# Will this change to a Trainium2 kernel pass its check?

The kernel runs 3 model parts in a row (sdxl, openelm, qwen317) on the 8 cores of one Trainium2 chip. It is written with Tile and Bass and kept as a source tree under src/, which a build step joins into one file. The check builds it, runs it in the instruction-level simulator with the race detector on, and compares the outputs with a reference. The source before the change passes.

## The change

~~~diff
--- a/src/common/exchange.py
+++ b/src/common/exchange.py
@@ -18,9 +18,11 @@
             s.pool.wait(s.pool, s.pool.did(s.pool.eng.memset(k.t["mark"][:], 0.0)))
         s.finished(s.pool, "mark")
 @contextmanager
-def around(k, groups, stream=None, output=None):
+def around(k, groups, stream=None, output=None, marks=(0, 0)):
     received = [ap for _, acquire in groups for ap in acquire] + ([output[0][:]] if output else [])
-    with k.tc.collective(replica_groups=ALL, shared_outs=received, sems=len(groups) + bool(output), stream=stream) as cc:
+    with k.tc.collective(replica_groups=ALL, shared_outs=received, sems=len(groups) + 3, stream=stream) as cc:
+        if marks[0]:
+            mark(k, marks[0], (cc, cc.sems[-2]))
         if output:
             to_rank_zero(k, cc, [(cc.sems[-1], *output)])
         left = list(zip(cc.sems, groups))
@@ -30,6 +32,8 @@
         yield send_next
         while left:
             send_next()
+        if marks[1]:
+            mark(k, marks[1], (cc, cc.sems[-3]))
 def all_gather(k, pairs, delay=0, output=None):
     with k.tc.collective(replica_groups=ALL, shared_outs=[dst for dst, _ in pairs] + ([output[0][:]] if output else []), sems=len(pairs) + 2) as cc:
         gather(k, cc, cc.sems[1:], pairs, delay)
--- a/src/openelm/ffn.py
+++ b/src/openelm/ffn.py
@@ -50,7 +50,7 @@
 def exchange(k):
     t = k.t
     return around(k, pieces_to_owners([(t["e_rsRa"], [(0, t["e_rsS0"])]), (t["e_rsRb"], [(0, t["e_rsS1a"]), (768, t["e_rsS1b"])])]), stream="sums",
-                  output=(t["y0R"], t["y0"]))
+                  output=(t["y0R"], t["y0"]), marks=(12, 8))
 def total(s):
     t, pe = s.k.t, s.pe
     p = t.bank("q_intake", "sums")[:, 0:384]
--- a/src/schedule.py
+++ b/src/schedule.py
@@ -37,29 +37,29 @@
         with cross.exchange(k) as exchange:
             rows.first(k)
             exchange.rows()
-            stream.go("up0", got=["h2Ra", "h2Rb"], behind=True)
+            stream.go("up0", "down0", got=["h2Ra", "h2Rb"], behind=True)
             cross.run(k)
             exchange.sums()
-            stream.go("up1", sent=["coS0", "coS1"], got=["coR0", "coR1"])
+            stream.go("up1", "down1", sent=["coS0", "coS1"], got=["coR0", "coR1"])
             rows.last(k)
             exchange.gather()
             setup.burst(k, "small_tables", k.pool, tables.small_loads(k))
-            stream.go("down0", "down1", "e_qkv", "e_wo0", "e_wo1", "e_gate", sent=["h3Sa"])
+            stream.go("down2", "down3", "e_qkv", "e_wo0", "e_wo1", "e_wo2", "e_gate", sent=["h3Sa"])
             ffn.run(k)
             exchange.hidden_sums()
-            stream.go("e_wo2", *q("gate", 0, 1), sent=["rsS0", "rsS1", "rsS2", "rsS3a", "rsS3b"])
+            stream.go(*q("gate", 0, 2), sent=["rsS0", "rsS1", "rsS2", "rsS3a", "rsS3b"])
             hand_over.run(k)
             exchange.keys()
-            stream.go("e_up", "e_down", *q("gate", 1, 2), sent=["e_kvS"])
+            stream.go("e_up", "e_down", *q("gate", 2, 3), behind=True)
             e_attn.run(k)
             exchange.next_gather()
         with e_ffn.exchange(k):
-            stream.go(*q("gate", 2, 8), *q("up", 0, 1), sent=["e_hSa", "e_hSb"])
+            stream.go(*q("gate", 3, 8), *q("up", 0, 4), behind=True)
             e_ffn.run(k)
-        stream.go(*q("up", 1, 3), sent=["e_rsS0", "e_rsS1a", "e_rsS1b"])
+        stream.go(*q("up", 4, 7), behind=True)
         q_intake.run(k)
         q_ffn.gather(k)
-        stream.go(*q("up", 3, 8), *q("down", 0, 4), behind=True)
+        stream.go(*q("up", 7, 8), *q("down", 0, 4), behind=True)
         q_intake.store_out(k)
         q_ffn.run(k)
         q_ffn.exchange(k)
--- a/src/sdxl/cross.py
+++ b/src/sdxl/cross.py
@@ -142,11 +142,12 @@
             issue(self.cc, recv, sends, acquire)
     def keys(self):
         issue(self.cc, self.cc.sems[7], *e_qkv.sends(self.k))
+        mark(self.k, 6, (self.cc, self.cc.sems[10]))
     def next_gather(self):
         gather(self.k, self.cc, self.cc.sems[8:10], e_ffn.rows(self.k), block=False)
 @contextmanager
 def exchange(k):
     names = "h2Ra", "h2Rb", "coR0", "coR1", "h3Ra", "h3Rb", "h3Rc", "rsRa", "rsRb", "kvR", "e_hRa", "e_hRb"
-    with beside(k, [k.t[n][:] for n in names], 10) as cc:
+    with beside(k, [k.t[n][:] for n in names], 11) as cc:
         yield Exchange(k, cc)
 
--- a/src/sdxl/loads.py
+++ b/src/sdxl/loads.py
@@ -17,7 +17,7 @@
         dst, w = t["s_w" + n[0]], tiles(ins["sdxl_w_" + n])
         for i, (a, b) in enumerate(((0, 7), (7, 10))):
             out[f"{n}{i}"] = [(dst, dst[:, a:b, :], w[:, a:b, :])]
-    for i, load in enumerate(in_columns(t["s_wdn"], t["s_wdn"][:], tiles(ins["sdxl_w_down"]))):
+    for i, load in enumerate(in_columns(t["s_wdn"], t["s_wdn"][:], tiles(ins["sdxl_w_down"]), 4)):
         out[f"down{i}"] = [load]
     return out
 
~~~

## Review

The change adds marks to around and cross.keys, moves stream loads earlier and splits the SDXL down load into four. The first question is what mark, issue, gather and collective semaphores do in src/common/exchange.py.

~~~text
$ cat -n src/common/exchange.py | sed -n '1,80p'
1	from contextlib import contextmanager
2	from concourse.tile import TO_THE_HBM_SIBLING
3	from src.common.order import section
4	from src.common.peers import arms, route
5	ALL = [list(range(8))]
6	def issue(cc, recv, sends, acquire, block=False):
7	    inc = 0
8	    for dst, src, kind, pattern, sizes in sends:
9	        inc += cc.remote_dma_broadcast_einops(dst, src, remote_sem=recv, sizes=sizes or None, **{kind: pattern})
10	    cc.wait_inc(recv, inc, acquire=acquire, block_collective=block)
11	def mark(k, delay=1, pair=None):
12	    if pair:
13	        cc, sem = pair
14	        cc.remote_sem_update_broadcast(sem, signals=TO_THE_HBM_SIBLING)
15	        cc.wait_inc(sem, 1, block_collective=True)
16	    with section(k, "mark") as s:
17	        for _ in range(delay):
18	            s.pool.wait(s.pool, s.pool.did(s.pool.eng.memset(k.t["mark"][:], 0.0)))
19	        s.finished(s.pool, "mark")
20	@contextmanager
21	def around(k, groups, stream=None, output=None):
22	    received = [ap for _, acquire in groups for ap in acquire] + ([output[0][:]] if output else [])
23	    with k.tc.collective(replica_groups=ALL, shared_outs=received, sems=len(groups) + bool(output), stream=stream) as cc:
24	        if output:
25	            to_rank_zero(k, cc, [(cc.sems[-1], *output)])
26	        left = list(zip(cc.sems, groups))
27	        def send_next():
28	            recv, (sends, acquire) = left.pop(0)
29	            issue(cc, recv, sends, acquire)
30	        yield send_next
31	        while left:
32	            send_next()
33	def all_gather(k, pairs, delay=0, output=None):
34	    with k.tc.collective(replica_groups=ALL, shared_outs=[dst for dst, _ in pairs] + ([output[0][:]] if output else []), sems=len(pairs) + 2) as cc:
35	        gather(k, cc, cc.sems[1:], pairs, delay)
36	        if output:
37	            to_rank_zero(k, cc, [(cc.sems[0], *output)])
38	def gather(k, cc, sems, pairs, delay=0, block=True):
39	    counts = [cc.remote_dma_broadcast_einops(dst, src, remote_sem=recv, repeat="R p f -> S p R f") for recv, (dst, src) in zip(sems, pairs)]
40	    if delay:
41	        mark(k, delay, (cc, sems[-1]))
42	    for recv, count, (dst, _) in zip(sems, counts, pairs):
43	        cc.wait_inc(recv, count, acquire=[dst], block_collective=block)
44	def to_rank_zero(k, cc, sends, own=True):
45	    for rank, arm in arms(k):
46	        if rank:
47	            for recv, dst, src in sends:
48	                cc.remote_dma(dst[:, rank, :], src[:], remote_sem=recv, **route(arm, rank, 0)[0])
49	        else:
50	            cc.wait_entry_barrier(synchronizes=[])
51	            for recv, dst, _ in sends:
52	                cc.wait_inc(recv, sum(route(arm, 0, r)[1] for r in range(1, 8)), acquire=[dst[:, 0 if own else 1:8, :]])
53	def to_owners(dst, src):
54	    return dst, src[:], "rearrange", "R (S t) f -> S (R t) f", {}
55	def pieces_to_owners(pieces):
56	    return [([to_owners(dst[:, a:a + src.shape[-1]], src) for a, src in parts], [dst[:]]) for dst, parts in pieces]
57	def to_sibling(k, cc, sems, pairs, own=None):
58	    for rank, arm in arms(k):
59	        keywords, engines = route(arm, rank, rank ^ 1)
60	        sends = own[1](rank ^ 1) if own else []
61	        for dst, src in sends:
62	            cc.remote_dma(dst, src, remote_sem=sems[-1], **keywords)
63	        shared = len(sems) == 1
64	        for recv, (dst, src) in zip(sems * (len(pairs) if shared else 1), pairs):
65	            cc.remote_dma(dst[:], src[:], remote_sem=recv, **keywords)
66	        if own:
67	            cc.wait_inc(sems[-1], engines * len(sends), acquire=[own[0][:]])
68	        if shared:
69	            cc.wait_inc(sems[0], engines * len(pairs), acquire=[dst[:] for dst, _ in pairs])
70	        else:
71	            for recv, (dst, _) in zip(sems, pairs):
72	                cc.wait_inc(recv, engines, acquire=[dst[:]])
73	@contextmanager
74	def beside(k, received, n):
75	    with k.tc.collective(replica_groups=ALL, shared_outs=received, sems=n, stream="siblings", alternate_barrier_sems=True) as cc:
76	        yield cc
~~~

The printed lines show that mark, if given a pair, signals the HBM sibling and waits for one increment with block_collective set, and that in either case it then runs memsets on the pool engine; around puts its group semaphores first. The next question is how stream.go calls, sections and collectives are ordered in src/schedule.py.

~~~text
$ cat -n src/schedule.py | sed -n '1,80p'
1	from src.common import consts, setup
2	from src.common.order import section
3	from src.common.stream import Stream
4	from src.openelm import attn as e_attn, ffn as e_ffn, hand_over, loads as e_loads, plan as e_plan, tables
5	from src.qwen317 import ffn as q_ffn, intake as q_intake, loads as q_loads, plan as q_plan
6	from src.sdxl import attn, cross, cross_kv, ffn, loads as s_loads, plan as s_plan, qkv, rows
7	STEPS = ["setup", "s_self", "s_ckv", "s_mix", "s_oproj", "s_cq", "s_rows", "s_ag", "s_ffn", "s_rs", "e_in", "e_kv", "e_attn", "e_ag", "e_ffn", "e_rs",
8	         "q_in", "q_ag", "q_ffn", "q_rs", "q_sum", "end"]
9	def plan(k):
10	    for table in (consts.REGIONS, s_plan.REGIONS, e_plan.REGIONS, q_plan.REGIONS):
11	        k.t.place_all(table)
12	    for table in (s_plan.BANKS, e_plan.BANKS, q_plan.BANKS):
13	        k.t.plan_banks(table)
14	    return Stream(k, s_loads.loads(k) | e_loads.loads(k) | q_loads.loads(k))
15	def q(what, a, b):
16	    return [f"q_{what}{i}" for i in range(a, b)]
17	def run(k):
18	    stream = plan(k)
19	    with k.tc.manual_schedule():
20	        setup.load_first(k)
21	        stream.go("x", "qkv")
22	        with section(k, "constants") as s:
23	            consts.make(s)
24	        stream.go("ckv", "wo")
25	        setup.load_rows(k)
26	        stream.go("wcq", "wco")
27	        qkv.run(k)
28	        qkv.exchange(k)
29	        with attn.exchange(k) as send_next:
30	            setup.load(k)
31	            attn.run(k)
32	            send_next()
33	            with section(k, "sums") as s:
34	                consts.make_sums(s)
35	        stream.go("gate0", "gate1", sent=["opS0a", "opS0b", "opS0c", "opS1a", "opS1b", "ckvS"])
36	        cross_kv.halves(k)
37	        with cross.exchange(k) as exchange:
38	            rows.first(k)
39	            exchange.rows()
40	            stream.go("up0", got=["h2Ra", "h2Rb"], behind=True)
41	            cross.run(k)
42	            exchange.sums()
43	            stream.go("up1", sent=["coS0", "coS1"], got=["coR0", "coR1"])
44	            rows.last(k)
45	            exchange.gather()
46	            setup.burst(k, "small_tables", k.pool, tables.small_loads(k))
47	            stream.go("down0", "down1", "e_qkv", "e_wo0", "e_wo1", "e_gate", sent=["h3Sa"])
48	            ffn.run(k)
49	            exchange.hidden_sums()
50	            stream.go("e_wo2", *q("gate", 0, 1), sent=["rsS0", "rsS1", "rsS2", "rsS3a", "rsS3b"])
51	            hand_over.run(k)
52	            exchange.keys()
53	            stream.go("e_up", "e_down", *q("gate", 1, 2), sent=["e_kvS"])
54	            e_attn.run(k)
55	            exchange.next_gather()
56	        with e_ffn.exchange(k):
57	            stream.go(*q("gate", 2, 8), *q("up", 0, 1), sent=["e_hSa", "e_hSb"])
58	            e_ffn.run(k)
59	        stream.go(*q("up", 1, 3), sent=["e_rsS0", "e_rsS1a", "e_rsS1b"])
60	        q_intake.run(k)
61	        q_ffn.gather(k)
62	        stream.go(*q("up", 3, 8), *q("down", 0, 4), behind=True)
63	        q_intake.store_out(k)
64	        q_ffn.run(k)
65	        q_ffn.exchange(k)
66	        q_ffn.store_out(k)
~~~

The schedule lines show the order of the calls in run. The next question is what a stream.go in src/common/stream.py does with sent and got.

~~~text
$ cat -n src/common/stream.py | sed -n '1,70p'
1	RING = 6
2	def tiles(w, p=128):
3	    return w.rearrange("(k p) n -> p k n", p=p)
4	def runs(w, groups, tiles):
5	    return w.rearrange("(g p j) n -> p g j n", g=groups, j=tiles)
6	def in_columns(tensor, part, source, n=2):
7	    width = source.shape[-1] // n
8	    return [(tensor, part[..., width * i:width * i + width], source[..., width * i:width * i + width]) for i in range(n)]
9	class Stream:
10	    def __init__(self, k, loads):
11	        self.k, self.loads, self.i = k, loads, 0
12	        self.sems = [k.tc.alloc_semaphore(f"stream{i}") for i in range(RING)]
13	    def issue(self, done, steps):
14	        sp, counts = self.k.sp, [0] * RING
15	        for step in steps:
16	            for tensor, part, source in self.loads[step]:
17	                r = self.i % RING
18	                if counts[r]:
19	                    sp.wait_ge(self.sems[r], counts[r])
20	                sp.dma_start(out=part, in_=source).then_inc(self.sems[r], 16)
21	                counts[r] += 16
22	                done.setdefault((self.sems[r], counts[r]), []).append(tensor[:])
23	                self.i += 1
24	    def go(self, *steps, sent=(), got=(), behind=False):
25	        got = (*got, *["mark"] * behind)
26	        k, done = self.k, {}
27	        with k.tc.tile_critical(name="stream_" + steps[0], done=done):
28	            for name in sent:
29	                k.sp.clobber_nop([k.sp.lower_ap(k.t[name][:])])
30	            for name in got:
31	                k.sp.keepalive_nop([k.sp.lower_ap(k.t[name][:])])
32	            self.issue(done, steps)
33	            next(iter(done.values())).extend(k.t[name][:] for name in (*sent, *got))
~~~

The schedule places marked loads inside the cross and e_ffn collectives. The next question is where cross.Exchange puts its mark and which semaphores each method uses.

~~~text
$ cat -n src/sdxl/cross.py | sed -n '85,152p'
85	    for i in (2, 3):
86	        pe.wait(*q[i - 2])
87	        q.append(g.queries(i, dve))
88	    s.ready(pe, pe.n, t["s_wcq"])
89	    for i in (2, 3, 1):
90	        g.scores(i, q[i])
91	    warm(s, 5, "cross")
92	    for i in (2, 3):
93	        g.maxima(i)
94	        g.exponentials(i)
95	    g.turn(0, g.normalize(0))
96	    warm(s, 3, "cross")
97	    g.maxima(1)
98	    g.exponentials(1)
99	    for i in (2, 3):
100	        g.turn(i, g.normalize(i))
101	    put = {2: g.put(2, dve), 3: g.put(3, act)}
102	    theirs = g.mix(2, put[2], dve), g.mix(3, put[3], act)
103	    put[0] = g.put(0, act)
104	    normed = g.normalize(1)
105	    pair, mix, w = t.pair_of("cross", "theirs"), (lambda i: t["cmT"][:, i, :]), (lambda i: t["s_wco"][:, i % BLOCKS, :])
106	    for each in theirs:
107	        pe.wait(*each)
108	    def send(b, lane):
109	        n = project(s, pair, mix, w, range(BLOCKS, 2 * BLOCKS), banks=(b,))[0]
110	        s.ready(lane, lane.take(pe, n, t[f"coS{b}"][:], pair[:, b, 0:320]), t[f"coS{b}"])
111	    send(0, act)
112	    g.turn(1, normed)
113	    put[1] = g.put(1, dve)
114	    own = [g.mix(0, put[0], act)]
115	    send(1, dve)
116	    own.append(g.mix(1, put[1], act))
117	    for each, part in zip(own, (range(0, 3), range(3, 5))):
118	        pe.wait(*each)
119	        project(s, t.pair_of("cross", "next"), mix, w, part, first=False, last=False)
120	def run(k):
121	    t, others = k.t, (k.pair[0], k.pair[1], k.pair[3])
122	    with section(k, "cross") as s:
123	        s.early(s.act, t["cqT"][:, 0, 0:1], t["cP"][:, 0, 0:1], t["stc"][:, 10:11], t["c_xn"][:, 0:1])
124	        s.early(s.dve, t["cqT"][:, 3, 0:1], t["stc"][:, 0:1], t["c_xn"][:, 1:2])
125	        attend(s)
126	        s.finished(s.pe, "h2Ra", "h2Rb", "ckT", "cqT", "cP", "cPT", "cmT", "cvH", "s_wco", "ident", *k.pair)
127	        s.seal(s.act, s.dve)
128	        s.finished(s.act, "stc", "cP", "cPT", "cmT", "cqT", "c_xn", "epsc", *others)
129	        s.finished(s.dve, "stc", "cP", "cPT", "cmT", "cqT", "c_xn", *others)
130	class Exchange:
131	    def __init__(self, k, cc):
132	        self.k, self.cc = k, cc
133	    def rows(self):
134	        to_sibling(self.k, self.cc, self.cc.sems[0:1], [(self.k.t["h2R" + x], self.k.t["h2S" + x]) for x in "ab"])
135	        mark(self.k)
136	    def sums(self):
137	        to_sibling(self.k, self.cc, self.cc.sems[1:2], [(self.k.t[f"coR{b}"], self.k.t[f"coS{b}"]) for b in range(2)])
138	    def gather(self):
139	        gather(self.k, self.cc, self.cc.sems[2:5], ffn.rows(self.k))
140	    def hidden_sums(self):
141	        for recv, (sends, acquire) in zip(self.cc.sems[5:7], ffn.sums(self.k)):
142	            issue(self.cc, recv, sends, acquire)
143	    def keys(self):
144	        issue(self.cc, self.cc.sems[7], *e_qkv.sends(self.k))
145	    def next_gather(self):
146	        gather(self.k, self.cc, self.cc.sems[8:10], e_ffn.rows(self.k), block=False)
147	@contextmanager
148	def exchange(k):
149	    names = "h2Ra", "h2Rb", "coR0", "coR1", "h3Ra", "h3Rb", "h3Rc", "rsRa", "rsRb", "kvR", "e_hRa", "e_hRb"
150	    with beside(k, [k.t[n][:] for n in names], 10) as cc:
151	        yield Exchange(k, cc)
~~~

The SDXL loads now split down into four pieces. The next question is what loads names.

~~~text
$ cat -n src/sdxl/loads.py | sed -n '1,40p'
1	from src.common.stream import in_columns, runs, tiles
2	from src.sdxl.config import KT_MEM
3	from src.sdxl.cross_kv import RUN
4	def loads(k):
5	    t, ins = k.t, k.ins
6	    out = {"x": [(t[f"x{j}"], t[f"x{j}"][:, :], ins["sdxl_x"][128 * j:128 * j + 128, :]) for j in range(2)]}
7	    out["qkv"] = [(t["s_w" + n], t["s_w" + n][:].rearrange("p (g j) n -> p g j n", j=2), runs(ins["sdxl_w_" + n], 5, 2)) for n in "kvq"]
8	    out["ckv"] = [(t["mem"], t["mem"][:], ins["sdxl_mem"][:, :])]
9	    out["ckv"] += [(t["s_wckv"], t["s_wckv"][:, i].rearrange("p (g j) n -> p g j n", j=RUN), runs(ins[n], KT_MEM // RUN, RUN))
10	                   for i, n in enumerate(("sdxl_w_ck", "sdxl_w_cv"))]
11	    wo, dst = ins["sdxl_w_o"], t["s_wo"]
12	    out["wo"] = [(dst, dst[:, 0:2, :], tiles(wo[0:256, :])), (dst, dst[0:64, 2, :], wo[256:320, :])]
13	    for n, cuts in (("cq", (0, 5, 10)), ("co", (0, 3, 5))):
14	        w, dst = tiles(ins["sdxl_w_" + n]), t["s_w" + n]
15	        out["w" + n] = [(dst, dst[:, a:b, :], w[:, a:b, :]) for a, b in zip(cuts, cuts[1:])]
16	    for n in ("gate", "up"):
17	        dst, w = t["s_w" + n[0]], tiles(ins["sdxl_w_" + n])
18	        for i, (a, b) in enumerate(((0, 7), (7, 10))):
19	            out[f"{n}{i}"] = [(dst, dst[:, a:b, :], w[:, a:b, :])]
20	    for i, load in enumerate(in_columns(t["s_wdn"], t["s_wdn"][:], tiles(ins["sdxl_w_down"]))):
21	        out[f"down{i}"] = [load]
22	    return out
~~~

Whether two live tiles share bytes depends on placement. The next question is what the SDXL regions are, with their offsets and the phases they live in.

~~~text
$ cat -n src/sdxl/plan.py | sed -n '1,80p'
1	from src.common.arena import F32, BF16
2	BANKS = {
3	    "ln1": [("turned", (0, 1, 2), ()), ("vectors", (7,), ()), ("spare", (6,), ())],
4	    "qkv": [("spare", (6,), ()), ("k", (4, 5), ()), ("v", (7, 0), ()), ("q", (1, 2), ()), ("last", (3,), ()), ("mem", (4, 5), ("k",))],
5	    "attn": [("scores", (0, 1), ()), ("turned", (2, 3), ()), ("mixed", (4, 4, 4), ()), ("spare", (7,), ()), ("product", (6,), ()),
6	             ("out0", (5, 7, 6), ("product", "spare")), ("out1", (0, 1, 3, 2), ("scores", "turned")), ("idle", (4,), ("mixed",))],
7	    "rows": [("sums", (0, 1), ()), ("spread", (2, 3, 4, 5), ()), ("small", (2,), ("spread",)),
8	             ("keys_turned", (7,), ()), ("turned", (3, 2, 7), ("spread", "small", "keys_turned")), ("next", (4, 5), ("spread",)), ("spare", (6,), ())],
9	    "cross": [("next", (4, 5), ()), ("queries", (6, 7, 6, 7), ()), ("scores", (0, 1, 2, 3), ()), ("spare", (7,), ("queries",)),
10	              ("turned", (0, 1, 2, 3), ("scores",)), ("mixed", (6, 7, 6, 7), ("queries", "spare")), ("theirs", (2, 3), ("turned",))],
11	    "ffn": [("spare", (7,), ()), ("vectors", (6,), ()), ("ring", tuple(range(8)), ("spare", "vectors"))],
12	}
13	REGIONS = [
14	    ("s_wq", 0, [128, 10, 320], BF16, "setup", "s_self"),
15	    ("s_wk", 6400, [128, 10, 320], BF16, "setup", "s_self"),
16	    ("s_wv", 12800, [128, 10, 320], BF16, "setup", "s_self"),
17	    ("s_wckv", 19200, [128, 2, 16, 160], BF16, "setup", "s_self"),
18	    ("s_wo", 29440, [128, 3, 1280], BF16, "setup", "s_self"),
19	    *((f"opS0{c}", 47360 + 1024 * i, [128, n], BF16, "s_self", "s_mix") for i, (c, n) in enumerate(zip("abc", (512, 512, 256)))),
20	    *((f"opS1{c}", 49920 + 1280 * i, [128, 640], BF16, "s_self", "s_mix") for i, c in enumerate("ab")),
21	    ("s_wcq", 60160, [128, 10, 640], BF16, "setup", "s_rows"),
22	    ("s_wco", 72960, [128, 5, 1280], BF16, "setup", "s_rows"),
23	    ("s_wg", 0, [128, 10, 640], BF16, "s_mix", "s_ffn"),
24	    ("s_wu", 12800, [128, 10, 640], BF16, "s_mix", "s_ffn"),
25	    ("s_wdn", 111360, [128, 5, 1280], BF16, "s_mix", "s_ffn"),
26	    ("stl", 105088, [128, 20], F32, "s_rows", "s_rows"),
27	    ("resid", 133376, [128, 640], F32, "s_oproj", "end"),
28	    ("rows7", 135936, [128, 640], BF16, "setup", "e_in"),
29	    ("norm4", 25600, [128, 4, 640], BF16, "s_rows", "s_rows"),
30	    ("xg", 105472, [128, 640], F32, "s_rows", "s_rows"),
31	    *((f"opR{m}", 37120 + 2560 * m, [128, 1280], BF16, "s_self", "s_oproj") for m in range(2)),
32	    ("ckvR", 141312, [128, 8, 320], BF16, "s_self", "s_mix"),
33	    *((f"h3R{c}", a, [128, 8, 128 * n], BF16, "s_oproj", "s_ffn") for c, a, n in (("a", 146432, 1), ("b", 148480, 2), ("c", 152576, 2))),
34	    ("rsRa", 156672, [128, 3840], BF16, "s_oproj", "e_in"),
35	    ("rsRb", 164352, [128, 1280], BF16, "s_oproj", "e_in"),
36	    ("y0R", 166912, [128, 8, 640], BF16, "s_oproj", "end"),
37	    *((f"x{j}", 156672 + 2560 * j, [128, 1280], BF16, "setup", "s_self") for j in range(2)),
38	    *((f"xn{j}", 161792 + 2560 * j, [128, 1280], BF16, "s_self", "s_self") for j in range(2)),
39	    ("st1", 132608, [128, 64], F32, "s_self", "s_self"),
40	    ("st2", 132864, [128, 30], F32, "s_self", "s_self"),
41	    ("hT", 177152, [128, 10, 256], BF16, "s_self", "s_self"),
42	    *((name, a, [128, 2, 256], BF16, "s_self", "s_self") for name, a in (("qT", 187392), ("kTo", 188928), ("kTr", 190464))),
43	    *((name, a, [64, 256], BF16, "s_self", "s_self") for name, a in (("qT2", 188416), ("kTo2", 189952), ("kTr2", 191488))),
44	    ("vo", 192000, [128, 2, 320], BF16, "s_self", "s_self"),
45	    ("vr", 193280, [128, 2, 320], BF16, "s_self", "s_self"),
46	    ("P", 194560, [128, 4, 512], BF16, "s_self", "s_self"),
47	    ("PT", 198656, [128, 3, 4, 256], BF16, "s_self", "s_self"),
48	    ("mixS", 52480, [128, 3, 256], BF16, "setup", "s_self"),
49	    ("xr", 204800, [128, 640], BF16, "setup", "s_oproj"),
50	    ("mem", 111360, [128, 2048], BF16, "setup", "s_self"),
51	    ("memT", 115456, [128, 16, 128], BF16, "s_self", "s_self"),
52	    ("ckvS", 138752, [128, 320], BF16, "s_self", "s_mix"),
53	    ("ckT", 92160 + 1280, [128, 5, 128], BF16, "s_rows", "s_rows"),
54	    ("c_xn", 94720, [128, 640], BF16, "s_rows", "s_rows"),
55	    *((f"{n}H", 90880 + 1280 * i, [128, 640], BF16, "s_oproj", "s_rows") for i, n in enumerate(("ck", "cv"))),
56	    *((f"h2{x}a", 85760 + 1280 * i, [128, 2, 3, 64], BF16, "s_rows", "s_rows") for i, x in enumerate("SR")),
57	    *((f"h2{x}b", 86528 + 1280 * i, [128, 2, 2, 64], BF16, "s_rows", "s_rows") for i, x in enumerate("SR")),
58	    *((f"co{x}{b}", 88320 + 640 * (2 * i + b), [128, 320], BF16, "s_rows", "s_rows") for i, x in enumerate("SR") for b in range(2)),
59	    ("cqT", 96000, [128, 10, 64], BF16, "s_rows", "s_rows"),
60	    ("cmT", 97280, [128, 10, 64], BF16, "s_rows", "s_rows"),
61	    ("cP", 98560, [128, 10, 128], BF16, "s_rows", "s_rows"),
62	    ("cPT", 101120, [128, 10, 128], BF16, "s_rows", "s_rows"),
63	    ("stc", 103680, [128, 32], F32, "s_rows", "s_rows"),
64	    ("f_xn", 103808, [128, 640], BF16, "s_rows", "s_rows"),
65	    *((f"h3S{c}", a, [128, 2, n, 64], BF16, "s_rows", "s_ag") for c, a, n in (("a", 139776, 1), ("b", 140032, 2), ("c", 140544, 2))),
66	    ("hid", 187392, [128, 5, 512], BF16, "s_ffn", "s_ffn"),
67	    ("gel", 192512, [128, 2, 512], BF16, "s_ffn", "s_ffn"),
68	    *((f"rsS{m}", 194560 + 2560 * m, [128, 1280], BF16, "s_ffn", "s_rs") for m in range(3)),
69	    *((f"rsS3{c}", 202240 + 1280 * i, [128, 640], BF16, "s_ffn", "s_rs") for i, c in enumerate("ab")),
70	    ("y0", 204800, [128, 640], BF16, "e_in", "end"),
71	]
~~~

The moved loads also write OpenELM tiles. The next question is what the OpenELM regions are, with their offsets and the phases they live in.

~~~text
$ cat -n src/openelm/plan.py | sed -n '1,80p'
1	from src.common.arena import F32, BF16
2	BANKS = {
3	    "e_in": [("picked", (0,), ()), ("small", (1,), ()), ("turned", (2,), ()), ("spare", (3,), ()), ("products", (4, 5), ()), ("sums", (6, 7), ()),
4	             ("kv_turned", (1,), ("small",)), ("q_turned", (2,), ("turned",))],
5	    "e_attn": [("scores", (0, 1, 2), ()), ("spare", (5,), ()), ("turned", (3, 4, 5), ("spare",)), ("values", (6,), ()), ("sums", (7,), ()),
6	               ("mixed", (6, 0, 3), ("values", "scores", "turned")), ("small", (1,), ("scores",)), ("rows_turned", (2,), ("scores",))],
7	    "e_ffn": [("picked", (7,), ()), ("spare", (6,), ()), ("ring", tuple(range(7)), ("spare",))],
8	}
9	REGIONS = [
10	    ("e_wq", 25600, [128, 12, 768], BF16, "s_ag", "e_in"),
11	    ("e_wkv", 44032, [128, 2, 12, 192], BF16, "s_ag", "e_in"),
12	    ("e_wo", 53248, [128, 6, 1536], BF16, "s_ag", "e_attn"),
13	    ("e_wg", 71680, [128, 12, 448], BF16, "s_ag", "e_ffn"),
14	    ("e_wu", 82432, [128, 12, 448], BF16, "s_rs", "e_ffn"),
15	    ("e_wdn", 93184, [128, 4, 1536], BF16, "s_ag", "e_ffn"),
16	    ("e_tab", 207360, [96, 2, 5, 64], F32, "s_ffn", "e_in"),
17	    ("e_mask", 209920, [128, 256], BF16, "s_ffn", "e_attn"),
18	    ("e_cs", 210688, [96, 2, 32], BF16, "s_ag", "s_ffn"),
19	    ("e_g", 210816, [96, 2, 64], BF16, "s_ag", "s_ffn"),
20	    ("e_iq", 211072, [128, 1], F32, "s_ag", "s_ffn"),
21	    ("e_ik", 206080, [128, 256], BF16, "s_ffn", "s_ffn"),
22	    ("kvR", 125952, [128, 8, 3, 32], BF16, "s_oproj", "e_attn"),
23	    ("e_hRa", 127488, [128, 8, 128], BF16, "s_oproj", "e_ffn"),
24	    ("e_hRb", 141312, [128, 8, 256], BF16, "s_oproj", "e_ffn"),
25	    ("e_rsRa", 156672, [128, 1536], BF16, "e_rs", "q_in"),
26	    ("e_rsRb", 159744, [128, 1536], BF16, "e_rs", "q_in"),
27	    ("y1R", 61440, [128, 8, 384], BF16, "e_ffn", "end"),
28	    ("ste", 132352, [128, 32], F32, "e_in", "q_in"),
29	    ("rows_bf", 177152, [128, 512], BF16, "e_in", "q_in"),
30	    ("squares", 193536, [128, 512], BF16, "e_in", "q_in"),
31	    ("diag", 211392, [128, 128], BF16, "e_in", "q_in"),
32	    ("e_hT", 178176, [128, 12, 32], BF16, "e_in", "e_in"),
33	    ("e_q5", 179200, [96, 5, 64], F32, "e_in", "e_in"),
34	    ("e_qr", 186880, [96, 5, 64], F32, "e_in", "e_in"),
35	    ("e_tmp", 180480, [96, 2, 5, 64], F32, "e_in", "e_in"),
36	    ("e_rot", 183040, [96, 6, 64], BF16, "e_in", "e_in"),
37	    ("e_kvS", 183808, [128, 96], BF16, "e_in", "e_kv"),
38	    ("e_qT", 184064, [64, 3, 128], BF16, "e_in", "e_attn"),
39	    ("e_v", 184832, [128, 3, 2, 64], BF16, "e_attn", "e_attn"),
40	    ("e_P", 185600, [128, 3, 256], BF16, "e_attn", "e_attn"),
41	    ("e_sq", 185600, [96, 5, 64], F32, "e_in", "e_in"),
42	    ("e_PT", 187392, [128, 3, 2, 128], BF16, "e_attn", "e_attn"),
43	    ("e_mT", 188928, [128, 6, 32], BF16, "e_attn", "e_attn"),
44	    ("e_hSa", 189440, [128, 4, 32], BF16, "e_attn", "e_ag"),
45	    ("e_hSb", 189696, [128, 8, 32], BF16, "e_attn", "e_ag"),
46	    ("e_hid", 190208, [128, 4, 256], BF16, "e_ffn", "e_ffn"),
47	    ("e_sil", 192512, [128, 2, 256], BF16, "e_ffn", "e_ffn"),
48	    ("e_rsS0", 194560, [128, 1536], BF16, "e_ffn", "e_rs"),
49	    *((f"e_rsS1{c}", 197632 + 1536 * i, [128, 768], BF16, "e_ffn", "e_rs") for i, c in enumerate("ab")),
50	    ("y1", 200704, [128, 384], BF16, "q_in", "end"),
51	]
~~~

The moved loads also write Qwen gate and up tiles earlier. The next question is what the Qwen regions are, with their offsets and the phases they live in.

~~~text
$ cat -n src/qwen317/plan.py | sed -n '1,80p'
1	from src.common.arena import F32, BF16
2	BANKS = {
3	    "q_intake": [("sums", (0,), ()), ("small", (3,), ()), ("turned", (4,), ()), ("spare", (5,), ())],
4	    "q_ffn": [("gated", (0, 1, 2, 3), ()), ("turned", (4, 5), ()), ("spare", (7,), ()), ("down", (6, 7, 0, 1), ("gated", "spare"))],
5	    "q_sum": [("sums", (2, 3), ()), ("spare", (4,), ())],
6	}
7	REGIONS = [
8	    *((f"q_wg{i}", 3072 * i, [128, 2, 768], BF16, "s_rs", "q_ffn") for i in range(8)),
9	    *((f"q_wu{i}", 24576 + 3072 * i, [128, 2, 768], BF16, "e_ag", "q_ffn") for i in range(8)),
10	    *((f"q_wdn{a}", 105472 + 12288 * a, [128, 3, 2048], BF16, "e_rs", "q_ffn") for a in range(2)),
11	    ("pickQ", 211136, [128, 64], F32, "s_ffn", "q_sum"),
12	    ("q_hR", 147456, [128, 8, 192], BF16, "q_ag", "q_ffn"),
13	    ("q_rsR", 156672, [128, 2048], BF16, "q_rs", "q_sum"),
14	    ("y2R", 53248, [64, 8, 512], BF16, "q_ffn", "end"),
15	    ("q_hS", 178176, [128, 12, 16], BF16, "q_in", "q_ag"),
16	    ("q_hT", 179200, [128, 16, 128], BF16, "q_ffn", "q_ffn"),
17	    ("q_sil", 183296, [128, 2, 384], BF16, "q_ffn", "q_ffn"),
18	    ("q_hn", 184832, [128, 768], BF16, "q_ffn", "q_ffn"),
19	    ("q_hid", 187392, [128, 6, 128], BF16, "q_ffn", "q_ffn"),
20	    *((f"q_rsS{n}", 194560 + 1024 * n, [128, 512], BF16, "q_ffn", "q_rs") for n in range(4)),
21	]
~~~

Regions: q_wu0 to q_wu6 lie over e_wq at 25600, and q_wu6 also over e_wkv at 44032, both ending in e_in. Open hazards: old readers of those bytes, more semaphores than the pool has, an engine cycle through mark. Which lib files define the collective?

~~~text
$ grep -rnE 'def (collective|remote_sem_update_broadcast|wait_inc|wait_entry_barrier|clobber_nop|keepalive_nop|tile_critical)\b|alternate_barrier_sems|block_collective|shared_outs' lib/concourse
(library or docs, not printed)
~~~

The grep pointed to lib/concourse/tile.py from line 607 for collectives: for a slot of sems, not a kept semaphore, the marker that wait_inc leaves is by default not executed itself; if block_collective=True is passed, Pool executes a wait on that slot. The plans import from src/common/arena.py. This read asks how places over the same bytes with first and last phases are treated.

~~~text
$ cat -n src/common/arena.py | sed -n '1,50p'
1	from concourse import mybir
2	F32, BF16 = mybir.dt.float32, mybir.dt.bfloat16
3	SLAB = 212480
4	SIZE = {F32: 4, BF16: 2}
5	class Arena:
6	    def __init__(self, nc, steps):
7	        self.nc, self.steps, self.regions, self.at, self.uses = nc, steps, [], {}, {}
8	        slab = nc.alloc_sbuf_tensor("arena", [128, SLAB // 4], F32)
9	        self.base = nc.lookup_mloc(slab).addr
10	        self.pair = [nc.alloc_psum_tensor(f"pair{i}", [128, 2, 512], F32) for i in range(4)]
11	    def plan_banks(self, table):
12	        for stage, uses in table.items():
13	            holder = {}
14	            for use, banks, leaving in uses:
15	                for q in banks:
16	                    assert holder.get(q, use) in (use, *leaving), f"{stage}: {use} takes bank {q} of {holder[q]}"
17	                    holder[q] = use
18	            self.uses[stage] = {use: banks for use, banks, _ in uses}
19	    def banks(self, stage, use):
20	        return [self.pair[q // 2][:, q % 2, :] for q in self.uses[stage][use]]
21	    def bank(self, stage, use, i=0):
22	        return self.banks(stage, use)[i]
23	    def pair_of(self, stage, use, i=0):
24	        a, b = self.uses[stage][use][2 * i:2 * i + 2]
25	        assert a % 2 == 0 and b == a + 1
26	        return self.pair[a // 2]
27	    def place(self, name, offset, shape, dtype, first, last):
28	        size = SIZE[dtype]
29	        for n in shape[1:]:
30	            size *= n
31	        a, b = self.steps.index(first), self.steps.index(last)
32	        assert a <= b and name not in self.at, f"{name}: {first} comes after {last}, or a name used twice"
33	        assert offset % 32 == 0 and offset + size <= SLAB, f"{name}: [{offset}, {offset + size}) does not fit"
34	        for other, lo, hi, c, d in self.regions:
35	            clash = offset < hi and lo < offset + size and a <= d and c <= b
36	            assert not clash, f"{name} and {other} share bytes while both are live"
37	        self.regions.append((name, offset, offset + size, a, b))
38	        self.at[name] = self.nc.alloc_sbuf_tensor_at(name, list(shape), dtype, offset=self.base + offset)
39	    def place_all(self, table):
40	        for row in table:
41	            self.place(*row)
42	    def __getitem__(self, name):
43	        return self.at[name]
~~~

Line 36 of src/common/arena.py refuses shared bytes by phase. The down load is cut into four while e_wo and Qwen pieces move. This listing asks who names s_wdn, e_wo, e_wq or e_wkv, and which lanes announce them.

~~~text
$ grep -rnE 's_wdn|e_wo|e_wq|e_wkv|e_wg|s_wg|s_wu|down[0-9]|in_columns' src
src/sdxl/plan.py:23:    ("s_wg", 0, [128, 10, 640], BF16, "s_mix", "s_ffn"),
src/sdxl/plan.py:24:    ("s_wu", 12800, [128, 10, 640], BF16, "s_mix", "s_ffn"),
src/sdxl/plan.py:25:    ("s_wdn", 111360, [128, 5, 1280], BF16, "s_mix", "s_ffn"),
src/sdxl/ffn.py:31:            product(gates, t["s_wg"], i, steps)
src/sdxl/ffn.py:33:                product(ups, t["s_wu"], i, steps)
src/sdxl/ffn.py:38:        product(gates, t["s_wg"], i, GATHER_TILES[-1])
src/sdxl/ffn.py:40:            product(ups, t["s_wu"], i, GATHER_TILES[-1])
src/sdxl/ffn.py:43:        product(ups, t["s_wu"], i)
src/sdxl/ffn.py:59:        partial_sums(s, banks, lambda i, m: t["hid"][:, i, 128 * m:128 * m + 128], lambda i: t["s_wdn"][:, i, :], range(HIDDEN), ready,
src/sdxl/ffn.py:61:        s.finished(s.pe, "ident", "vstage1", "h3Ra", "h3Rb", "h3Rc", "s_wg", "s_wu", "s_wdn", "hid")
src/sdxl/loads.py:1:from src.common.stream import in_columns, runs, tiles
src/sdxl/loads.py:20:    for i, load in enumerate(in_columns(t["s_wdn"], t["s_wdn"][:], tiles(ins["sdxl_w_down"]))):
src/qwen317/loads.py:1:from src.common.stream import in_columns, runs
src/qwen317/loads.py:12:        for i, load in enumerate(in_columns(t[f"q_wdn{a}"], t[f"q_wdn{a}"][:], w[a])):
src/schedule.py:47:            stream.go("down0", "down1", "e_qkv", "e_wo0", "e_wo1", "e_gate", sent=["h3Sa"])
src/schedule.py:50:            stream.go("e_wo2", *q("gate", 0, 1), sent=["rsS0", "rsS1", "rsS2", "rsS3a", "rsS3b"])
src/common/stream.py:6:def in_columns(tensor, part, source, n=2):
src/openelm/attn.py:50:                inst = pe.eng.matmul(sums(t)[32 * q:32 * q + 32, :], t["e_mT"][:, i, :], t["e_wo"][:, i, 384 * q:384 * q + 384], start=False, stop=i == 5)
src/openelm/attn.py:73:        s.finished(s.pe, *(t[x] for x in ("e_qT", "kvR", "ident", "pair4", "e_mask", "e_v", "e_P", "e_PT", "e_mT", "e_wo", "rows_bf", "diag", "ste")), *k.pair)
src/openelm/hand_over.py:27:        s.finished(s.pe, *(t[x] for x in ("ident", "identf", "pair4", "sumE", "sumO", "lanes7", "rows7", "rsRa", "rsRb", "resid", "rows_bf", "diag", "ste", "e_hT", "e_wq", "e_wkv", "e_rot")), *k.pair)
src/openelm/plan.py:10:    ("e_wq", 25600, [128, 12, 768], BF16, "s_ag", "e_in"),
src/openelm/plan.py:11:    ("e_wkv", 44032, [128, 2, 12, 192], BF16, "s_ag", "e_in"),
src/openelm/plan.py:12:    ("e_wo", 53248, [128, 6, 1536], BF16, "s_ag", "e_attn"),
src/openelm/plan.py:13:    ("e_wg", 71680, [128, 12, 448], BF16, "s_ag", "e_ffn"),
src/openelm/ffn.py:13:    inside = [[(0, w, 128 * a)] for a in range(last) for w in ("e_wg", "e_wu")] + [[(0, "e_wg", 384), (64, "e_wu", 384)]]
src/openelm/ffn.py:45:        s.finished(s.pe, "ident", "identf", "resid", "e_hRa", "e_hRb", "e_wg", "e_wu", "e_wdn", "e_hid")
src/openelm/loads.py:5:    out = {"e_qkv": [(t["e_wkv"], by_run(t["e_wkv"][:, a]), runs(ins["openelm_w_" + n], 4, 3)) for a, n in enumerate("kv")]}
src/openelm/loads.py:6:    out["e_qkv"] += [(t["e_wq"], by_run(t["e_wq"][:]), runs(ins["openelm_w_q"], 4, 3))]
src/openelm/loads.py:9:        out[f"e_wo{i}"] = [(t["e_wo"], t["e_wo"][:, 2 * i:2 * i + 2, :], wo[:, 2 * i:2 * i + 2, :])]
src/openelm/qkv.py:11:            w = t["e_wkv"][:, :, tile, 64 * h:64 * h + 64] if what else t["e_wq"][:, tile, 256 * h:256 * h + 256]
~~~

The grep in lib/concourse pointed to tile.py line 1256 for the broadcast update that mark uses. This read asks what it waits for and whether it counts one.

~~~text
$ cat -n lib/concourse/tile.py | sed -n '1256,1325p'
(library or docs, not printed)
~~~

Line 1294 of tile.py passes the signal the result of _entry_barrier_wait_once. The semaphore limit stays unread and open. The question now is whether the changed kernel passes.

## Verdict

1. The change moves weight loads earlier, cuts s_wdn into four loads, replaces some sent waits by mark, and adds marks in around and Exchange.keys.
2. Bytes: q_wu0 to q_wu6 (24576 to 46080) lie over s_wu, e_wq and e_wkv, which end in s_ffn and e_in. Line 61 of src/sdxl/ffn.py and line 27 of hand_over.py announce their PE reads, and both sections precede the loads. e_wo2 lies over s_wcq, announced at cross.py line 88. s_wdn at 111360 lies over mem and memT, which end in s_self. The Arena assertion at line 36 still holds, as the change touches no REGIONS table; it does not look at loads.
3. Dropped sent names: those nops held SP behind the sends. The loads do not write e_kvS, e_hS or e_rsS, so likely pacing alone is lost; Tile likely orders later writers itself.
4. Pieces: 1280 / 4 = 320 columns. s_wu was already loaded in two pieces by two stream.go calls, though cut along its middle axis and not in columns.
5. Counts: sems[10] in cross and sems[-2], sems[-3] in around are apart from group and output slots. One sibling signal meets a wait for 1.
6. Blocking: in mark the signal precedes the wait on Pool, in the same order on each core, and needs no later load, so a cycle is unlikely.
7. Open: the semaphore limit, for one more slot in cross, three more in attn.exchange and two more in e_ffn.exchange, was not read. This weighs most; it likely holds.

Forecast: passes.

## The check

~~~text
tile_stack_sdxl_openelm_qwen317.py: 42 modules, 1949 lines
Relative error of output 0 in the simulator: 4.930e-03
Relative error of output 1 in the simulator: 6.193e-03
Relative error of output 2 in the simulator: 7.274e-03
1 passed
~~~

## What the pass rests on

The check passed, so the changed kernel holds, though the semaphore limit was never read. The question now is whether the new mark of Exchange.keys depends on a slot of its own, shown by giving it sems[7], which issue counts for the kvR arrivals.

The new mark in Exchange.keys counts the sibling's signal on sems[10], apart from sems[7], which counts the arrivals for kvR. With both on sems[7], a signal of one from the sibling can raise the count while pieces of kvR are still on their way, since a signal carries no data and does not wait for the eight cores' sends to land. The race detector should report a semaphore race on that slot.

~~~diff
--- a/src/sdxl/cross.py
+++ b/src/sdxl/cross.py
@@ -142,7 +142,7 @@
             issue(self.cc, recv, sends, acquire)
     def keys(self):
         issue(self.cc, self.cc.sems[7], *e_qkv.sends(self.k))
-        mark(self.k, 6, (self.cc, self.cc.sems[10]))
+        mark(self.k, 6, (self.cc, self.cc.sems[7]))
     def next_gather(self):
         gather(self.k, self.cc, self.cc.sems[8:10], e_ffn.rows(self.k), block=False)
 @contextmanager
~~~

The build likely accepts the kernel, and the simulator should stop with SemaphoreRace on the slot of sems[7], where the sibling's signal and the kvR arrivals can both meet the same wait.

~~~text
tile_stack_sdxl_openelm_qwen317.py: 42 modules, 1949 lines
E   concourse.bass_interp.WorkerRaceCondition: Worker process crashed during simulation: 1 (exit code 1), 4 (exit code 1), 5 (exit code 1), 6 (exit code 1), 7 (exit code 1)
E   Worker 1 raised bass_rust.SemaphoreRace: PE (I-18739) waits for semaphore $124 collective_9_88 >= 16, which can be met by core 0 (I-5952) (incremented it to 2), core 3 (I-5952) (incremented it to 4), core 4 (I-5952) (incremented it to 6), core 5 (I-5952) (incremented it to 8), core 6 (I-5952) (incremented it to 10), core 2 (I-5952) (incremented it to 12), core 7 (I-5952) (incremented it to 14), core 1 (I-5952) (incremented it to 16) and also by core 0 (I-5952) (incremented it to 2), core 3 (I-5952) (incremented it to 4), core 4 (I-5952) (incremented it to 6), core 5 (I-5952) (incremented it to 8), core 6 (I-5952) (incremented it to 10), core 2 (I-5952) (incremented it to 12), core 7 (I-5952) (incremented it to 14), core 1 (I-5952) (incremented it to 16), core 1 (I-5954) (incremented it to 17): on hardware the wait may pass after either.
E   (The other workers' errors are in this exception's `raised`, and on stderr.)
1 failed
~~~

## Why

In `Exchange.keys` of src/sdxl/cross.py, `issue` counts the kvR arrivals on `sems[7]`, while the new `mark` signals and waits on `sems[10]`, which no other method of `Exchange` uses. The changed kernel passed. With that `mark` moved to `sems[7]`, the run failed with SemaphoreRace: on core 0, a PE wait for at least 16 could be met by eight increments of 2, one from each core, and also by a set with core 1's further increment to 17. The runs do not isolate the marks in `around`, the earlier loads, the dropped `sent` names or the four `s_wdn` pieces. In these runs the kernel held where a mark's signal had a slot apart from the counted arrivals, as also in `all_gather`, and failed where the two shared one.

Read before the verdict: src/common/exchange.py:1-80, src/schedule.py:1-80, src/common/stream.py:1-70, src/sdxl/cross.py:85-152, src/sdxl/loads.py:1-40, src/sdxl/plan.py:1-80, src/openelm/plan.py:1-80, src/qwen317/plan.py:1-80, src/common/arena.py:1-50, lib/concourse/tile.py:1256-1325.
